# Will this change to a Trainium2 kernel pass its check?

The kernel runs 3 model parts in a row (loftr, citri, dsdec) on the 8 cores of one Trainium2 chip. It is written with Tile and Bass and kept as a source tree under src/, which a build step joins into one file. The check builds it, runs it in the instruction-level simulator with the race detector on, and compares the outputs with a reference. The source before the change passes.

## The change

~~~diff
--- a/src/common/stream.py
+++ b/src/common/stream.py
@@ -1,4 +1,5 @@
 from src.common.kernel import RING
+SHORT = dict(max_dma_last_dim=1024)
 def run(k, first, loads):
     sp = k.nc.sync
     for i, (out, src, credits) in enumerate(loads, first):
@@ -6,7 +7,7 @@
             sp.wait_ge(k.ring[i % RING], 16 * (i // RING))
         for sem, value in credits:
             sp.wait_ge(sem, value)
-        sp.dma_start(out=out, in_=src).then_inc(k.ring[i % RING], 16)
+        sp.dma_start(out=out, in_=src, **({} if len(out.shape) > 2 and out.shape[-1] > 512 else SHORT)).then_inc(k.ring[i % RING], 16)
 PIECES = 4
 def pieces(load):
     out, src, credits = load
--- a/src/dsdec/context.py
+++ b/src/dsdec/context.py
@@ -1,5 +1,4 @@
 from src.common import stream
-from src.common.gemm import product
 from src.dsdec.plan import WUV
 def context(k, n, t, blocks, ready):
     nc, a = k.nc, k.a
@@ -18,19 +17,20 @@
             ins.then_inc(k.pe, 1)
             n = n._replace(pe=n.pe + 1)
     return n
-def copies(k, n, pe):
-    for h, (engine, copy, sem) in enumerate(((k.nc.scalar, k.nc.scalar.copy, k.act), (k.nc.vector, k.nc.vector.tensor_copy, k.dve))):
-        engine.wait_ge(k.pe, pe - 1 + h)
-        copy(k.a.ctxT[:, 2 * h:2 * h + 2, :].rearrange("p c n -> p (c n)"), k.a.f32(h)[:, 0:192]).then_inc(sem, 1)
-    return n._replace(act=n.act + 1, dve=n.dve + 1)
-def mix(k, n, mark):
+def copied(k, n, h, pe):
+    engine, copy, sem = ((k.nc.scalar, k.nc.scalar.copy, k.act), (k.nc.vector, k.nc.vector.tensor_copy, k.dve))[h]
+    engine.wait_ge(k.pe, pe)
+    copy(k.a.ctxT[:, 2 * h:2 * h + 2, :].rearrange("p c n -> p (c n)"), k.a.f32(h)[:, 0:192]).then_inc(sem, 1)
+    return n._replace(**({"dve": n.dve + 1} if h else {"act": n.act + 1}))
+def mix(k, n, act, dve, mark):
     nc, a = k.nc, k.a
-    for b in range(4):
-        stream.wait(nc.tensor, k, WUV + b)
-    nc.tensor.wait_ge(k.act, n.act)
-    nc.tensor.wait_ge(k.dve, n.dve)
-    for h in range(16):
-        ins = product(k, a.f32(2)[:, h * 6:h * 6 + 6], ((a.wuv[c][:, h * 128:h * 128 + 128], a.ctxT[:, c, h:96:16]) for c in range(4)))
+    for c in range(4):
+        stream.wait(nc.tensor, k, WUV + c)
+        if c % 2 == 0:
+            nc.tensor.wait_ge(*((k.dve, dve) if c else (k.act, act)))
+        for h in range(16):
+            ins = nc.tensor.matmul(a.f32(2)[:, h * 6:h * 6 + 6], a.wuv[c][:, h * 128:h * 128 + 128], a.ctxT[:, c, h:96:16],
+                                   start=c == h == 0, stop=c == 3, skip_group_check=True)
     ins.then_inc(k.pe, 1)
     nc.vector.wait_ge(k.pe, n.pe + 1)
     nc.vector.tensor_copy(a.mixs[:].rearrange("p h b -> p (h b)"), a.f32(2)[:, 0:96]).then_inc(mark, 1)
--- a/src/dsdec/latent.py
+++ b/src/dsdec/latent.py
@@ -32,8 +32,8 @@
     return n._replace(pe=n.pe + 2, act=n.act + 2, dve=n.dve + 2)
 def back(k, n, dve):
     k.nc.tensor.wait_ge(k.dve, dve)
-    transposes.turn(k, 3, ((k.a.newT[:, c, :], c * 128) for c in range(4))).then_inc(k.pe, 1)
+    transposes.turn(k, 2, ((k.a.newT[:, c, :], c * 128) for c in range(4))).then_inc(k.pe, 1)
     k.nc.vector.wait_ge(k.pe, n.pe + 1)
-    k.nc.vector.tensor_copy(k.a.latn[:], k.a.bf(3)[0:6, 0:512]).then_inc(k.dve, 1)
+    k.nc.vector.tensor_copy(k.a.latn[:], k.a.bf(2)[0:6, 0:512]).then_inc(k.dve, 1)
     return n._replace(pe=n.pe + 1, dve=n.dve + 1)
 
--- a/src/dsdec/plan.py
+++ b/src/dsdec/plan.py
@@ -7,7 +7,7 @@
     "wuv3 wo3 wgate wupg "
 )
 PROJECT = (
-    "ones5 wo3 mixall "
+    "ones5 wo3 mixall wupg "
 )
 MLP = (
     "wdown3 ones5 oall x3 xn xnq vc3 xg2 ones11 eps r4 wgate wupg gt ut tt "
--- a/src/dsdec/vectors.py
+++ b/src/dsdec/vectors.py
@@ -34,8 +34,7 @@
         for i in range(3):
             k.nc.vector.memset(a.whose[32 * i:32 * i + 32, t, 3 * t + i:3 * t + i + 1], 1.0).then_inc(k.dve, 1)
     return n._replace(dve=n.dve + 7, pool=n.pool + 2)
-def pad(k, n, w, pe=0):
-    k.nc.gpsimd.wait_ge(k.pe, pe)
+def pad(k, n, w):
     k.nc.gpsimd.memset(w[:, :, 352:384], 0.0).then_inc(k.pool, 1)
     return n._replace(pool=n.pool + 1)
 def gains(k, n, w, first, width, *ready):
--- a/src/schedule.py
+++ b/src/schedule.py
@@ -162,11 +162,9 @@
         t = latent.turn(k, n)
         n = p = scores.pack(k, t)
         n = vectors.pad(k, n, k.a.wgate)
-        consts.warm(k, 3, 10)
-        n = y = down.parts(k, down.own(k, n, range(4, 6)), 0)
-        n = down.gated(k, n, range(2), y.pe)
+        n = y = down.parts(k, n, 0)
         n = g = latent.gains(k, n, t.pe)
-        n = down.gated(k, n, range(2, 4), y.pe)
+        n = down.gated(k, n, range(4), y.pe)
         k.nc.tensor.wait_ge(k.act, p.act)
         k.nc.tensor.wait_ge(k.dve, p.dve)
         n = scores.past(k, n, 0, range(2))
@@ -175,31 +173,28 @@
         n = weights.maximum(k, n, 0, u.pe)
         n = scores.new(k, n, key.dve)
         n = b = weights.bias(k, n, 0)
+        n = x = latent.back(k, n, key.dve)
         n = e = weights.powers(k, n, 0, b.dve)
         n = v = scores.past(k, n, 1, range(5))
-        n = down.own(k, n, range(6, 8))
-        n = y = down.parts(k, n, 1)
+        n = down.own(k, n, range(4, 6))
+        n = f = weights.factors(k, n, 0, e.act)
+        n = c = weights.turn(k, n, 0, f.dve)
+        n = y = down.parts(k, down.own(k, n, range(6, 8)), 1)
         stream.run(k, plan3.WUP, load3.up(k, y.pe))
-        n = vectors.pad(k, n, k.a.wupg, y.pe)
         n = weights.maximum(k, n, 1, v.pe)
         n = b = weights.bias(k, n, 1)
-        consts.warm(k, 2, 8)
-        n = f = weights.factors(k, n, 0, e.act)
         n = e = weights.powers(k, n, 1, b.dve)
-        n = c = weights.turn(k, n, 0, f.dve)
-        n = x = latent.back(k, n, key.dve)
-        consts.warm(k, 4, 10)
         n = context.context(k, n, 0, (0, 1), ((k.act, c.act), (k.dve, x.dve)))
-        consts.warm(k, 4, 6)
         n = f = weights.factors(k, n, 1, e.act)
         n = c = weights.turn(k, n, 1, f.dve)
         n = y = down.gated(k, n, range(4, 8), y.pe)
         n = context.context(k, n, 0, (2, 3), ())
         n = context.context(k, n, 1, (0, 1), ((k.dve, c.dve),))
+        n = one = context.copied(k, n, 0, n.pe)
         n = out2.turn(k, n, y.dve, k.mark.y1r)
         n = context.context(k, n, 1, (2, 3), ())
-        n = context.copies(k, n, n.pe)
-        n = context.mix(k, n, k.mark.mixs)
+        n = two = context.copied(k, n, 1, n.pe)
+        n = context.mix(k, n, one.act, two.dve, k.mark.mixs)
         consts.warm(k, 3, 24)
         close(k, n, "attend")
     return n
@@ -230,18 +225,19 @@
         rows.store(k, k.y0[:, :], k.outs[0][:, :])
         send(0)
         with section(k, "project", "34", plan3.PROJECT, ("os", 1, "os")):
+            n = vectors.pad(k, n, a.wupg)
             n = oproj3.oproj(k, n, k.mark.os)
             consts.warm(k, 3, 32)
             close(k, n, "project")
         send(1)
         stream.release(k)
-        with section(k, "mlp", "2356", plan3.MLP, ("hid3", 1, "hid3")):
+        with section(k, "mlp", "2357", plan3.MLP, ("hid3", 1, "hid3")):
             stream.behind(k, 4)
             stream.run(k, plan3.WDOWN, load3.down(k))
-            consts.warm(k, 6, 16)
+            consts.warm(k, 7, 16)
             n = mlp3.norm(k, n)
             n = mlp3.gate(k, n, k.mark.hid3)
-            consts.warm(k, 6, 24)
+            consts.warm(k, 7, 24)
             close(k, n, "mlp")
         with solo(k, "y1", k.y1[:, :], a.y1r[:]):
             rows.landed(k, k.y1, k.far.y1, pieces[1], out2.places(k, k.y1), k.own.y1, (k.mark.y1r, 1), k.mark.y1)
~~~

## Review

The change splits the context copies, moves the latent turn back from bank 3 to bank 2, shifts wupg padding into the project section, changes the mlp warm bank and sets a DMA dimension cap. This read of src/schedule.py asks what the sections list as banks and tiles and how the attend section is ordered.

~~~text
$ cat -n src/schedule.py | sed -n '125,204p'
125	        before = n.act
126	        stream.behind(k, 1)
127	        stream.run(k, plan2.WSQ, [load2.squeeze(k), load3.keys(k), load2.excite(k)])
128	        load3.latent(k)
129	        n = up.run(k, n, False, free=[before - 3 + b for b in range(4)], between=down.rows(k, n, before))
130	        n = cache.copied(k, n._replace(pe=n.pe + 1), 3, two, pe)
131	        n = gate.sums(k, n, k.mark.gate)
132	        m, act = n, n.act
133	        n = down.partial(k, n, range(1), act)
134	        n = gate.squeeze(k, n, k.mark.gate)
135	        n = vectors.gains(k, n, k.a.wkv, 0, 72, (k.small.latent, 16))
136	        n = down.partial(k, n, range(1, 8), act)
137	        close(k, n, "pair")
138	    return n
139	def third(k, n):
140	    a = k.a
141	    with section(k, "gate", "0123456", plan3.GATE, ("kvs", 1, "kvs"), ("qs", 2, "qs")):
142	        stream.behind(k, 2)
143	        stream.run(k, plan3.ROT, load3.third(k))
144	        t = cache.turn_keys(k, n, 5)
145	        n = gate.excite(k, t, lambda n: cache.copy_keys(k, n, 5, t.pe))
146	        n = down.own(k, n, range(4))
147	        n = gate.forward(k, n)
148	        n = q = query3.project(k, n)
149	        n = query3.absorb(k, n, q, k.mark.qs, k.mark.kvs)
150	        n = r = cache.rotary(k, n, 0, 2)
151	        n = cache.rotary(k, n, 1, 0, (k.act, q.act))
152	        n = cache.latents(k, n, 4, (5, 1, (k.mark.qs, 2), (k.mark.qs, 2)))
153	        n = cache.latents(k, n, 5, (3, 2, (k.mark.kvs, 1), (k.dve, r.dve)))
154	        n = cache.rotary(k, n, 2, 4)
155	        close(k, n, "gate")
156	    return n
157	def fourth(k, n):
158	    with section(k, "attend", "01234567", plan3.ATTEND, ("mixs", 1, "mixs"), ("begun1", 1, "y1r")):
159	        k.nc.gpsimd.nop().then_inc(k.mark.begun1, 1)
160	        stream.behind(k, 3)
161	        stream.run(k, plan3.WUV + 1, load3.fourth(k))
162	        t = latent.turn(k, n)
163	        n = p = scores.pack(k, t)
164	        n = vectors.pad(k, n, k.a.wgate)
165	        consts.warm(k, 3, 10)
166	        n = y = down.parts(k, down.own(k, n, range(4, 6)), 0)
167	        n = down.gated(k, n, range(2), y.pe)
168	        n = g = latent.gains(k, n, t.pe)
169	        n = down.gated(k, n, range(2, 4), y.pe)
170	        k.nc.tensor.wait_ge(k.act, p.act)
171	        k.nc.tensor.wait_ge(k.dve, p.dve)
172	        n = scores.past(k, n, 0, range(2))
173	        n = key = latent.sums(k, n, g)
174	        n = u = scores.past(k, n, 0, range(2, 5))
175	        n = weights.maximum(k, n, 0, u.pe)
176	        n = scores.new(k, n, key.dve)
177	        n = b = weights.bias(k, n, 0)
178	        n = e = weights.powers(k, n, 0, b.dve)
179	        n = v = scores.past(k, n, 1, range(5))
180	        n = down.own(k, n, range(6, 8))
181	        n = y = down.parts(k, n, 1)
182	        stream.run(k, plan3.WUP, load3.up(k, y.pe))
183	        n = vectors.pad(k, n, k.a.wupg, y.pe)
184	        n = weights.maximum(k, n, 1, v.pe)
185	        n = b = weights.bias(k, n, 1)
186	        consts.warm(k, 2, 8)
187	        n = f = weights.factors(k, n, 0, e.act)
188	        n = e = weights.powers(k, n, 1, b.dve)
189	        n = c = weights.turn(k, n, 0, f.dve)
190	        n = x = latent.back(k, n, key.dve)
191	        consts.warm(k, 4, 10)
192	        n = context.context(k, n, 0, (0, 1), ((k.act, c.act), (k.dve, x.dve)))
193	        consts.warm(k, 4, 6)
194	        n = f = weights.factors(k, n, 1, e.act)
195	        n = c = weights.turn(k, n, 1, f.dve)
196	        n = y = down.gated(k, n, range(4, 8), y.pe)
197	        n = context.context(k, n, 0, (2, 3), ())
198	        n = context.context(k, n, 1, (0, 1), ((k.dve, c.dve),))
199	        n = out2.turn(k, n, y.dve, k.mark.y1r)
200	        n = context.context(k, n, 1, (2, 3), ())
201	        n = context.copies(k, n, n.pe)
202	        n = context.mix(k, n, k.mark.mixs)
203	        consts.warm(k, 3, 24)
204	        close(k, n, "attend")
~~~

Those lines show that the attend section holds banks 0 to 7 and lists mixs and begun1, with the old order of lines 162 to 204. This read asks where section and close come from and which banks the earlier sections list.

~~~text
$ cat -n src/schedule.py | sed -n '1,80p'
1	from src.citri import conv, down, gate, pair, up
2	from src.citri import load as load2
3	from src.citri import norm as norm2
4	from src.citri import out as out2
5	from src.citri import plan as plan2
6	from src.common import consts, exchange, rows, stream
7	from src.common.kernel import START
8	from src.common.sections import close, section, solo
9	from src.dsdec import cache, context, final, latent, scores, vectors, weights
10	from src.dsdec import down as down3
11	from src.dsdec import load as load3
12	from src.dsdec import mlp as mlp3
13	from src.dsdec import oproj as oproj3
14	from src.dsdec import plan as plan3
15	from src.dsdec import query as query3
16	from src.loftr import kv, load, mlp, norm, oproj, out, query, state
17	from src.loftr import plan as plan1
18	def first(k):
19	    with section(k, "state", "01234567", plan1.STATE, ("state", 4, "ssend"), ("taps", 1, "vc2")):
20	        load.start(k)
21	        n = consts.fixed(k, START)
22	        n = kv.counts(k, state.blank(k, n))
23	        k.nc.tensor.wait_ge(k.dve, 1)
24	        consts.warm(k, 3, 38)
25	        n = g = norm.gains(k, n)
26	        consts.warm(k, 3, 8)
27	        n = s = norm.stats(k, n, 0)
28	        n = r = norm.rows(k, n, 0, s.act)
29	        consts.warm(k, 3, 24)
30	        n, ready = norm.blocks(k, n, 0, r.pe, g.act)
31	        n = load2.taps(k, n, k.mark.taps)
32	        n = s = norm.stats(k, n, 1)
33	        n = p = kv.first(k, n, 0, ready)
34	        n = u = norm.rows(k, n, 1, s.act)
35	        n = m = kv.low(k, n, 0, p.pe)
36	        n, ready = norm.blocks(k, n, 1, u.pe, g.act)
37	        n = e = kv.power(k, n, 0, m.dve)
38	        k.nc.tensor.wait_ge(k.pool, 3)
39	        n = p = kv.second(k, n, 0, ready)
40	        n = m = kv.low(k, n, 1, p.pe)
41	        n = kv.keys(k, n, 0, e.act)
42	        n = p = kv.first(k, n, 1)
43	        n = e = kv.power(k, n, 1, m.dve)
44	        n = kv.values(k, n, 0, p.pe)
45	        n = p = kv.second(k, n, 1)
46	        f = n
47	        n = kv.keys(k, n, 1, e.act)
48	        n = kv.values(k, n, 1, p.pe)
49	        consts.warm(k, 5, 4)
50	        kv.state(k, f, 0, k.mark.state)
51	        n = kv.state(k, n, 1, k.mark.state)
52	        n = query.project(k, n)
53	        n = consts.means(k, n)
54	        close(k, n, "state")
55	    return n
56	def between(k, b, bank):
57	    before = []
58	    def wait(n):
59	        before.append(n.pe)
60	        return cache.turned(k, n, b, (bank,))
61	    return wait, lambda n: cache.copied(k, n, b, (bank,), before[0], alone=True)
62	def second(k, n):
63	    a = k.a
64	    with section(k, "dense", "4567", plan1.DENSE + plan2.DENSE, ("begun", 1, "h3 y0r"), ("norm3", 1, "wup", "0123")):
65	        k.nc.sync.wait_ge(k.dve, n.dve - 3)
66	        up, rest = load.weights(k, "w_mup", "w_mdown")
67	        stream.run(k, plan1.WO, [*load.weights(k, "w_o"), load3.cache(k, 0), *stream.pieces(up), load3.cache(k, 1), *stream.pieces(rest)])
68	        n = conv.diagonals(k, n, range(8))
69	        n = down.begin(k, n)
70	        n = state.total(k, n)
71	        n = query.mix(k, n)
72	        m = n
73	        n = oproj.begin(k, n)
74	        n = load.columns(k, n)
75	        n = o = oproj.run(k, n, m.dve)
76	        n = mlp.bias(k, n)
77	        late = []
78	        def more(n, act):
79	            late.extend((n.pe, ((7, 0, (k.act, act), (k.act, n.act - 1)),)))
80	            return cache.turned(k, n, 1, late[1])
~~~

Section entry and close come from src/common/sections.py. This read asks in what order the sections after attend use banks and the stream.

~~~text
$ cat -n src/schedule.py | sed -n '204,262p'
204	        close(k, n, "attend")
205	    return n
206	def run(k):
207	    a = k.a
208	    pieces = [len(rows.sends(places[0])) for places in (out.places(k, k.y0), out2.places(k, k.y1))]
209	    n = first(k)
210	    state.gather(k)
211	    n, *two = second(k, n)
212	    pair.norm(k, lambda arm: rows.arm_sends(k, arm, out.places(k, k.y0), k.far.y0, k.sent.y0, ((k.mark.y0r, 1),)), k.y0[:, :], a.y0r[:])
213	    stream.release(k)
214	    with exchange.together(k.tc, gate.gather(k), *query3.scatter(k)) as send:
215	        n = half(k, n, *two)
216	        send(0)
217	        stream.release(k)
218	        pair.parts(k, n)
219	        n = third(k, n)
220	        send(1, 2)
221	    stream.release(k)
222	    with exchange.together(k.tc, oproj3.gather_mix(k), oproj3.gather_o(k), mlp3.gather_hidden(k), down3.gather(k)) as send:
223	        n = fourth(k, n)
224	        with solo(k, "rows1", k.y1[:, :], a.y1r[:]):
225	            rows.send(k, (out2.places(k, k.y1), k.far.y1, k.sent.y1, ((k.mark.y1r, 1),)))
226	            k.nc.gpsimd.nop().then_inc(k.mark.rows1, 1)
227	        k.tc.no_sync_barrier()
228	        with solo(k, "y0", k.y0[:, :], a.y0r[:]):
229	            rows.landed(k, k.y0, k.far.y0, pieces[0], out.places(k, k.y0), k.own.y0, (k.mark.y0r, 1), k.mark.y0)
230	        rows.store(k, k.y0[:, :], k.outs[0][:, :])
231	        send(0)
232	        with section(k, "project", "34", plan3.PROJECT, ("os", 1, "os")):
233	            n = oproj3.oproj(k, n, k.mark.os)
234	            consts.warm(k, 3, 32)
235	            close(k, n, "project")
236	        send(1)
237	        stream.release(k)
238	        with section(k, "mlp", "2356", plan3.MLP, ("hid3", 1, "hid3")):
239	            stream.behind(k, 4)
240	            stream.run(k, plan3.WDOWN, load3.down(k))
241	            consts.warm(k, 6, 16)
242	            n = mlp3.norm(k, n)
243	            n = mlp3.gate(k, n, k.mark.hid3)
244	            consts.warm(k, 6, 24)
245	            close(k, n, "mlp")
246	        with solo(k, "y1", k.y1[:, :], a.y1r[:]):
247	            rows.landed(k, k.y1, k.far.y1, pieces[1], out2.places(k, k.y1), k.own.y1, (k.mark.y1r, 1), k.mark.y1)
248	        rows.store(k, k.y1[:, :], k.outs[1][:, :], send(2))
249	        with section(k, "down", "14", plan3.DOWN, ("fs", 1, "fs")):
250	            n = down3.down(k, n, k.mark.fs)
251	            consts.warm(k, 1, 30)
252	            close(k, n, "down")
253	        send(3)
254	    with section(k, "final", "0123", plan3.FINAL, *((f"out{q}", 1, f"y2r{q}") for q in range(4))):
255	        for sem, count in ((k.sent.pair, 48), (k.sent.y0, rows.FEW * pieces[0]), (k.sent.y1, rows.FEW * pieces[1])):
256	            k.nc.gpsimd.wait_ge(sem, count)
257	        n = final.total(k, n)
258	        close(k, n, "final")
259	    for q in range(4):
260	        k.nc.scalar.dma_start(out=k.outs[2][:, q * 512:q * 512 + 512], in_=k.a.y2r[q][:])
~~~

Project sits between send(0) and send(1) with banks 3 and 4, mlp with 2356. This read of src/common/sections.py asks what section, close and solo wait for and signal.

~~~text
$ cat -n src/common/sections.py | sed -n '1,70p'
1	CLOSERS = 4
2	def section(k, name, banks, names, *ready):
3	    done = {(getattr(k.fin, name), CLOSERS): k.a.pick(names, banks)} | {(getattr(k.mark, m), value): k.a.pick(*what) for m, value, *what in ready}
4	    return k.tc.tile_critical(name=name, done=done)
5	def solo(k, mark, *tensors):
6	    return k.tc.tile_critical(name=mark, done={(getattr(k.mark, mark), 1): list(tensors)})
7	def close(k, n, name):
8	    for engine, sem, count in ((k.nc.tensor, k.pe, n.pe), (k.nc.scalar, k.act, n.act), (k.nc.vector, k.dve, n.dve), (k.nc.gpsimd, k.pool, n.pool)):
9	        engine.wait_ge(sem, count)
10	        engine.nop().then_inc(getattr(k.fin, name), 1)
~~~

Close makes each of tensor, scalar, vector and gpsimd wait for its own count and then signal the section end. This search asks where in the whole of src the names wupg and wgate are placed, allocated or read.

~~~text
$ grep -rnE 'wupg|wgate\b|WUP\b|max_dma_last_dim' src
src/citri/plan.py:1:WUP, WDOWN, WSQ, WEX = 12, 16, 21, 23
src/citri/up.py:3:from src.citri.plan import WUP
src/citri/up.py:16:        ready = [[(k.dve, dve - 1 + i // 4), stream.landed(k, WUP + b // 4)] if own and o == 0 else [] for i, b in enumerate(ORDER)]
src/schedule.py:87:        stream.run(k, plan2.WUP, [*load2.up(k), *(load3.cache(k, b) for b in range(2, 4))])
src/schedule.py:164:        n = vectors.pad(k, n, k.a.wgate)
src/schedule.py:182:        stream.run(k, plan3.WUP, load3.up(k, y.pe))
src/schedule.py:183:        n = vectors.pad(k, n, k.a.wupg, y.pe)
src/common/arena.py:50:W1C = [("wupg", [128, 16, 384], BF)]
src/common/arena.py:54:W3B = [("wgate", [128, 16, 384], BF), ("hidall", [128, 8, 144], BF), ("fall", [128, 8, 96], BF)]
src/common/rows.py:33:        store = k.nc.sync.dma_start(out=out[i:i + 128, :], in_=every[i:i + 128, :], cond=k.pid == 0, max_dma_last_dim=512)
src/dsdec/mlp.py:5:from src.dsdec.plan import WGATE, WUP
src/dsdec/mlp.py:27:    for w, load, bank in ((a.wgate, WGATE, 2), (a.wupg, WUP, 3)):
src/dsdec/plan.py:1:LAT, WUK, WQ, ROT, WUV, WO, WGATE, WUP, WDOWN = (2, 7, 14, 15, 25, 26), 22, 17, 24, 27, 31, 32, 36, 40
src/dsdec/plan.py:7:    "wuv3 wo3 wgate wupg "
src/dsdec/plan.py:13:    "wdown3 ones5 oall x3 xn xnq vc3 xg2 ones11 eps r4 wgate wupg gt ut tt "
src/dsdec/load.py:20:    return [*(values(k, b) for b in range(1, 4)), o, *columns_of(k, k.a.wgate, "gate")]
src/dsdec/load.py:22:    return columns_of(k, k.a.wupg, "up", (k.pe, pe))
~~~

Lines 50 and 54 of src/common/arena.py list wupg and wgate with their shapes. This read asks which tensors share their regions.

~~~text
$ cat -n src/common/arena.py | sed -n '1,80p'
1	from src.common.ops import BF, F32
2	BASE, END = 16640, 229344
3	BANKS = 8
4	def lay(base, *items):
5	    out = {}
6	    for name, shape, dtype in items:
7	        size = 4 if dtype == F32 else 2
8	        for n in shape[1:]:
9	            size *= n
10	        out[name] = (base, shape, dtype)
11	        base += -(-size // 32) * 32
12	    return out, base
13	CONST = [
14	    ("ident", [128, 128], BF), ("ones5", [128, 128], BF), ("ones10", [128, 128], BF), ("ones11", [128, 128], BF),
15	    ("e0", [128, 184], BF), ("edge", [128, 4], F32), ("eps", [128, 4], F32), ("brow", [128, 4, 512], BF),
16	    ("vr1", [8, 128], BF), ("vr1b", [20, 128], BF), ("vc1", [128, 28], F32), ("vr2", [88, 128], BF), ("vr2b", [57, 128], BF), ("vc2", [128, 145], F32),
17	    ("vr3", [36, 128], BF), ("vc3", [128, 36], F32), ("turn", [64, 64], BF),
18	    ("whose", [96, 2, 6], BF), ("cs", [64, 2], F32), ("csb", [64, 2], BF),
19	]
20	ACT1 = [
21	    ("x", [128, 2, 512], BF), ("xh", [128, 2, 512], BF), ("st1", [128, 2, 6], F32), ("mv1", [128, 2, 2], F32), ("rs1", [128, 2], F32),
22	    ("hT", [128, 4, 192], BF), ("neg", [128, 2, 512], F32), ("ek", [128, 2, 512], BF), ("kk", [128, 2, 512], BF), ("vv", [128, 2, 4, 129], BF),
23	    ("ssend", [128, 4, 65], BF), ("sall", [128, 8, 260], BF), ("sn", [128, 4, 128], BF), ("sd", [128, 4, 128], BF),
24	    ("qT", [128, 4, 184], BF), ("mixT", [128, 4, 184], BF), ("x1b", [128, 4, 184], BF), ("c1", [128, 4, 184], BF), ("c1q", [128, 4, 184], BF),
25	    ("mu1", [128, 184], F32), ("rs2", [128, 184], F32), ("h2", [128, 4, 185], BF), ("gb1", [128, 8], F32), ("hid1", [128, 8, 184], BF),
26	]
27	KEEP = [("y0c", [128, 4, 184], BF), ("y0o", [128, 4, 128], BF), ("y0r", [128, 2, 512], BF)]
28	ACT2 = [
29	    ("ub", [128, 8, 128], BF), ("c2", [128, 8, 128], BF), ("c2q", [128, 8, 128], BF), ("mu2", [128, 128], F32), ("rs3", [128, 128], F32),
30	    ("h3", [128, 8, 129], BF), ("gb2", [128, 8], F32), ("h3p", [128, 8, 129], BF),
31	    ("hid2", [128, 8, 2, 132], BF), ("pat", [128, 14], BF), ("precv", [128, 8, 128], BF), ("ysb", [128, 8], BF),
32	    ("e2s", [128, 121], BF), ("e2r", [128, 8, 121], BF), ("sq", [128, 4], F32), ("sqb", [128, 1], BF), ("gl", [128, 3, 8], F32),
33	    ("y1T", [128, 8, 128], BF), ("y1r", [128, 1024], BF),
34	]
35	ACT3 = [
36	    ("x3f", [128, 8, 48], F32), ("x3", [128, 8, 48], BF), ("x3q", [128, 8, 48], BF), ("r3", [128, 48], F32), ("r3c", [48, 1], F32),
37	    ("qn", [128, 2, 48], BF), ("qr", [64, 2, 48], BF), ("qs", [128, 8, 10, 6], BF), ("qall", [128, 8, 10, 6], BF), ("qpad", [128, 5, 6, 32], BF),
38	    ("kvs", [48, 72], BF), ("kvall", [6, 8, 72], BF), ("latn", [6, 512], BF), ("lsq", [128, 24], BF), ("newg", [128, 4, 6], F32), ("lrs", [128, 6], F32), ("krt", [64, 6], BF),
39	    ("newT", [128, 5, 6], BF), ("P", [96, 2, 512], BF), ("smx", [96, 2, 6], F32), ("sown", [96, 2, 3], F32), ("snew", [96, 2], F32), ("dg", [96, 2, 96], BF), ("PT", [128, 2, 4, 96], BF), ("pn", [96, 2, 6], BF), ("PTn", [6, 2, 96], BF), ("ctxT", [128, 4, 96], BF),
40	    ("y2T", [128, 16, 48], BF), *((f"y2r{q}", [48, 512], BF) for q in range(4)), ("rotT", [64, 6, 512], BF),
41	]
42	PSEND = [("psend", [128, 8, 128], BF)]
43	ACT3B = [
44	    ("mixs", [128, 16, 6], BF), ("mixall", [128, 8, 96], BF), ("os", [128, 2, 48], BF), ("oall", [128, 8, 96], BF),
45	    ("xn", [128, 16, 48], F32), ("xnq", [128, 16, 48], BF), ("xg2", [128, 16, 48], BF), ("r4", [128, 48], F32),
46	    ("gt", [128, 3, 48], F32), ("tt", [128, 3, 48], F32), ("ut", [128, 3, 48], F32), ("hid3", [128, 3, 48], BF), ("fs", [128, 96], BF),
47	]
48	W1 = [("wk", [128, 4, 512], BF), ("wv", [128, 4, 512], BF), ("wq", [128, 4, 512], BF), ("wo", [128, 4, 512], BF)]
49	W1B = [("wdown", [128, 8, 1024], BF)]
50	W1C = [("wupg", [128, 16, 384], BF)]
51	W2 = [("wmup", [128, 4, 1024], BF), ("wmdown", [128, 8, 512], BF)]
52	W2B = [(f"wuv{b}", [128, 2048], BF) for b in range(4)]
53	W3 = [("wup", [128, 8, 1024], BF)]
54	W3B = [("wgate", [128, 16, 384], BF), ("hidall", [128, 8, 144], BF), ("fall", [128, 8, 96], BF)]
55	W4 = [(f"latT{b}", [128, 4, 512], BF) for b in range(3)]
56	DIAG = [("diag", [128, 8, 11, 128], BF)]
57	DIAGB = [*((f"latT{b}", [128, 4, 512], BF) for b in range(3, 6)), ("wo3", [128, 16, 256], BF)]
58	LATE = [("wdown3", [128, 24, 256], BF)]
59	OWN = [("wq3", [128, 16, 384], BF), ("wsq", [128, 8, 128], BF), ("wex", [128, 1024], BF), *((f"lat{b}", [128, 4, 512], BF) for b in range(6)),
60	       ("rot", [128, 6, 4, 64], BF),
61	       ("wkv", [128, 16, 72], BF), ("wuk", [128, 4, 2, 128], BF), ("wukT", [128, 2, 512], BF)]
62	def plan():
63	    spots, marks = {}, {}
64	    def put(mark, base, items, room=None):
65	        got, end = lay(base, *items)
66	        assert room is None or end <= base + room, (mark, end - base, room)
67	        spots.update(got)
68	        marks[mark] = end
69	        return end
70	    a = put("const", BASE, CONST)
71	    b = max(put("act1", a, ACT1), put("act3", a, ACT3))
72	    c = put("keep", b, KEEP)
73	    d = put("act2", c, ACT2)
74	    put("psend", spots["c2"][0], PSEND, 2048)
75	    put("act3b", c, ACT3B, 12832)
76	    e = put("w1", d, W1)
77	    put("w1b", d, W1B, e - d)
78	    put("w1c", d, W1C, e - d)
79	    f = put("w2", e, W2)
80	    put("w2b", e, W2B, f - e)
~~~

The arena puts wupg and wdown at one base (lines 77 and 78), so a wupg write must wait for the wdown readers. The hazards are bank 2, shared by latent.back, the context mix, and wupg padding against load and readers. This read of src/dsdec/latent.py asks what banks latent.back and gains use.

~~~text
$ cat -n src/dsdec/latent.py | sed -n '1,45p'
1	from src.common.gemm import product
2	from src.common.ops import AF, OP, spread
3	from src.common import transposes
4	from src.dsdec.config import VEC
5	def turn(k, n):
6	    kv = k.a.kvall[:].rearrange("b r c -> b (r c)")
7	    transposes.turn(k, 0, ((kv[:, c * 128:min(c * 128 + 128, 576)], c * 6) for c in range(5))).then_inc(k.pe, 1)
8	    return n._replace(pe=n.pe + 1)
9	def gains(k, n, pe):
10	    nc, a = k.nc, k.a
11	    nc.scalar.wait_ge(k.pe, pe)
12	    nc.scalar.activation(out=a.lsq[:], in_=a.bf(0)[:, 0:24], func=AF.Square).then_inc(k.act, 1)
13	    nc.vector.wait_ge(k.act, n.act + 1)
14	    lat = a.bf(0)[:, 0:24].rearrange("p (c b) -> p c b", c=4)
15	    nc.vector.tensor_tensor(a.newg[:], lat, spread(a.vc3[:, VEC["g_c"]:VEC["g_c"] + 4], 2, 6), OP.mult).then_inc(k.dve, 1)
16	    nc.vector.tensor_copy(a.krt[:], a.bf(0)[0:64, 24:30]).then_inc(k.dve, 1)
17	    return n._replace(act=n.act + 1, dve=n.dve + 2)
18	def sums(k, n, g):
19	    nc, a = k.nc, k.a
20	    nc.tensor.wait_ge(k.act, g.act)
21	    product(k, a.f32(1)[:, 0:6], ((a.ones5[:], a.lsq[:, c * 6:c * 6 + 6]) for c in range(4))).then_inc(k.pe, 1)
22	    nc.tensor.wait_ge(k.dve, g.dve)
23	    nc.tensor.matmul(a.f32(2)[0:64, 0:6], a.turn[:], a.krt[:], start=True, stop=True).then_inc(k.pe, 1)
24	    nc.scalar.wait_ge(k.pe, n.pe + 1)
25	    nc.scalar.activation(out=a.lrs[:], in_=a.f32(1)[:, 0:6], func=AF.Ln, bias=a.eps[:, 1:2]).then_inc(k.act, 1)
26	    nc.scalar.wait_ge(k.act, n.act + 1)
27	    nc.scalar.activation(out=a.lrs[:], in_=a.lrs[:], func=AF.Exp, scale=-0.5).then_inc(k.act, 1)
28	    nc.vector.wait_ge(k.pe, n.pe + 2)
29	    nc.vector.tensor_copy(a.newT[0:64, 4, :], a.f32(2)[0:64, 0:6]).then_inc(k.dve, 1)
30	    nc.vector.wait_ge(k.act, n.act + 2)
31	    nc.vector.tensor_tensor(a.newT[:, 0:4, :], a.newg[:], spread(a.lrs[:], 1, 4), OP.mult).then_inc(k.dve, 1)
32	    return n._replace(pe=n.pe + 2, act=n.act + 2, dve=n.dve + 2)
33	def back(k, n, dve):
34	    k.nc.tensor.wait_ge(k.dve, dve)
35	    transposes.turn(k, 3, ((k.a.newT[:, c, :], c * 128) for c in range(4))).then_inc(k.pe, 1)
36	    k.nc.vector.wait_ge(k.pe, n.pe + 1)
37	    k.nc.vector.tensor_copy(k.a.latn[:], k.a.bf(3)[0:6, 0:512]).then_inc(k.dve, 1)
38	    return n._replace(pe=n.pe + 1, dve=n.dve + 1)
~~~

Bank 2 of latent.back is last read by the vector copy at latent.py line 29, before the counts that back waits for at line 34. This read of src/dsdec/weights.py asks which bank turn uses, on which engines, and which counts it waits for.

~~~text
$ cat -n src/dsdec/weights.py | sed -n '1,75p'
1	from src.common import softmax
2	from src.dsdec.config import SCALE
3	from src.dsdec.scores import span
4	def maximum(k, n, t, pe):
5	    return softmax.maximum(k, n, span(k, t), k.a.smx[:, t, :], pe)
6	def bias(k, n, t):
7	    return softmax.bias(k, n, k.a.snew[:, t:t + 1], k.a.smx[:, t, :], SCALE)
8	def powers(k, n, t, dve):
9	    return softmax.powers(k, n, span(k, t), k.a.P[:, t, :], k.a.snew[:, t:t + 1], k.a.smx[:, t, :], SCALE, dve)
10	def factors(k, n, t, act):
11	    a = k.a
12	    return softmax.factors(k, n, a.smx[:, t, :], act, (a.dg[:, t, :], a.ident[0:96, 0:96]), (a.pn[:, t, :], a.whose[:, t, :]))
13	def turn(k, n, t, dve):
14	    nc, a = k.nc, k.a
15	    bank = a.f32(2 + t)
16	    nc.tensor.wait_ge(k.dve, dve)
17	    for j in range(4):
18	        nc.tensor.matmul(bank[:, j * 96:j * 96 + 96], a.P[:, t, j * 128:j * 128 + 128], a.dg[:, t, :], start=True, stop=True)
19	    nc.tensor.matmul(bank[0:6, 384:480], a.pn[:, t, :], a.ident[0:96, 0:96], start=True, stop=True).then_inc(k.pe, 1)
20	    engine, copy, sem = ((nc.scalar, nc.scalar.copy, k.act), (nc.vector, nc.vector.tensor_copy, k.dve))[t]
21	    engine.wait_ge(k.pe, n.pe + 1)
22	    copy(a.PT[:, t].rearrange("p j c -> p (j c)"), bank[:, 0:384]).then_inc(sem, 1)
23	    copy(a.PTn[:, t, :], bank[0:6, 384:480]).then_inc(sem, 1)
24	    return n._replace(pe=n.pe + 1, **({"dve": n.dve + 2} if t else {"act": n.act + 2}))
~~~

weights.turn at lines 15 to 19 writes bank 2 + t, so bank 2 for t = 0, after its own wait. This print of src/common/softmax.py asks which engine, tile and count each of maximum, bias, powers and factors uses.

~~~text
$ grep -rnE . src/common/softmax.py
1:from src.common.ops import AF, AX, OP
2:def maximum(k, n, src, stats, pe):
3:    k.nc.vector.wait_ge(k.pe, pe)
4:    k.nc.vector.reduce_max(stats[:, 0:1], src, AX.X).then_inc(k.dve, 1)
5:    return n._replace(dve=n.dve + 1)
6:def bias(k, n, apart, stats, scale):
7:    k.nc.vector.wait_ge(k.dve, n.dve)
8:    k.nc.vector.tensor_scalar(stats[:, 1:2], stats[:, 0:1], apart, -scale, OP.max, OP.mult).then_inc(k.dve, 1)
9:    return n._replace(dve=n.dve + 1)
10:def powers(k, n, src, out, apart, stats, scale, dve):
11:    act = k.nc.scalar
12:    act.wait_ge(k.dve, dve)
13:    act.activation(out=out, in_=src, func=AF.Exp, scale=scale, bias=stats[:, 1:2], accum_out=stats[:, 2:3]).then_inc(k.act, 1)
14:    act.activation(out=stats[:, 3:4], in_=apart, func=AF.Exp, scale=scale, bias=stats[:, 1:2]).then_inc(k.act, 1)
15:    return n._replace(act=n.act + 2)
16:def factors(k, n, stats, act, diagonal, own):
17:    v = k.nc.vector
18:    v.wait_ge(k.act, act)
19:    v.tensor_tensor(stats[:, 4:5], stats[:, 2:3], stats[:, 3:4], OP.add).then_inc(k.dve, 1)
20:    v.wait_ge(k.dve, n.dve + 1)
21:    v.reciprocal(stats[:, 5:6], stats[:, 4:5]).then_inc(k.dve, 1)
22:    v.wait_ge(k.dve, n.dve + 2)
23:    v.tensor_scalar(diagonal[0], diagonal[1], stats[:, 5:6], None, OP.mult).then_inc(k.dve, 1)
24:    v.tensor_scalar(own[0], own[1], stats[:, 5:6], stats[:, 3:4], OP.mult, OP.mult).then_inc(k.dve, 1)
25:    return n._replace(dve=n.dve + 4)
~~~

The softmax lines show vector and scalar order carried by counts. This read of src/citri/down.py lines 36 to 69 asks which banks parts, own, gated write and read and with what waits.

~~~text
$ cat -n src/citri/down.py | sed -n '36,84p'
36	def partial(k, n, blocks, act):
37	    nc, a = k.nc, k.a
38	    for i, o in enumerate(blocks):
39	        out = a.f32(o % 4)[:, 0:128]
40	        if o >= 4:
41	            nc.tensor.wait_ge(k.act, act + o - 3)
42	        product(k, out, ((block(a.wdown, i, o), a.hid2[:, i, 1, 0:128]) for i in range(8))).then_inc(k.pe, 1)
43	        at = VEC["b_down"] + o
44	        bias = a.vc2[:, at:at + 1]
45	        (nc.scalar if o < 5 else nc.vector).wait_ge(k.pe, n.pe + i + 1)
46	        if o < 5:
47	            nc.scalar.activation(out=a.psend[:, o, :], in_=out, func=AF.Identity, bias=bias).then_inc(k.act, 1)
48	        else:
49	            nc.vector.tensor_scalar(a.psend[:, o, :], out, bias, None, OP.add).then_inc(k.dve, 1)
50	    late = sum(o >= 5 for o in blocks)
51	    return n._replace(pe=n.pe + len(blocks), act=n.act + len(blocks) - late, dve=n.dve + late)
52	OWN = (6, 5)
53	def own(k, n, blocks):
54	    for o in blocks:
55	        out = k.a.f32(OWN[o // 4])[:, o % 4 * 128:o % 4 * 128 + 128]
56	        product(k, out, ((block(k.a.wdown, i, o), k.a.hid2[:, i, 0, 0:128]) for i in range(8)), start=o % 4 == 0, stop=False, shared=True)
57	    return n
58	def parts(k, n, h):
59	    a = k.a
60	    k.nc.tensor.wait_ge(k.pair.parts, HALF)
61	    k.nc.tensor.matmul(a.f32(OWN[h]), a.ident[:], a.precv[:, 4 * h:4 * h + 4, :], start=False, stop=True, skip_group_check=True).then_inc(k.pe, 1)
62	    return n._replace(pe=n.pe + 1)
63	def gated(k, n, blocks, pe):
64	    a = k.a
65	    k.nc.vector.wait_ge(k.pe, pe)
66	    for o in blocks:
67	        src = a.f32(OWN[o // 4])[:, o % 4 * 128:o % 4 * 128 + 128]
68	        k.nc.vector.scalar_tensor_tensor(a.y1T[:, o, :], src, a.gl[:, 2, o:o + 1], a.y0o[:, o % 4, :], OP.mult, OP.add).then_inc(k.dve, 1)
69	    return n._replace(dve=n.dve + len(blocks))
~~~

Own and parts write banks 6 and 5 (lines 52 to 62). This print of src/dsdec/load.py asks whether column loads touch columns 352 to 384.

~~~text
$ grep -rnE . src/dsdec/load.py
1:from src.common import stream
2:def cache(k, b):
3:    return k.a.lat[b][:], k.ins["dsdec_lat_past"][b].rearrange("(p j) c -> p j c", p=128), ()
4:def columns_of(k, tile, name, *credits):
5:    return stream.pieces((tile[:, :, 0:352], k.ins["dsdec_w_" + name].rearrange("(b p) c -> p b c", p=128), credits))
6:def values(k, b):
7:    return k.a.wuv[b][:], k.ins["dsdec_w_uv"].rearrange("(b p) h e -> p b (h e)", p=128)[:, b], ()
8:def keys(k):
9:    return k.a.wuk[:], k.ins["dsdec_w_uk"].rearrange("(b p) h e -> p b h e", p=128), ()
10:def rotary(k):
11:    return k.a.rot[:], k.ins["dsdec_rot_past"].rearrange("b (p j) c -> p b j c", p=128), ()
12:def queries(k):
13:    return stream.pieces((k.a.wq3[:], k.ins["dsdec_w_q"].rearrange("(b p) c -> p b c", p=128), ()))
14:def latent(k):
15:    k.nc.sync.dma_start(out=k.a.wkv[:], in_=k.ins["dsdec_w_kv"].rearrange("(b p) c -> p b c", p=128)).then_inc(k.small.latent, 16)
16:def third(k):
17:    return [rotary(k), *(cache(k, b) for b in range(4, 6)), values(k, 0)]
18:def fourth(k):
19:    o = k.a.wo3[:], k.ins["dsdec_w_o"].rearrange("(b p) c -> p b c", p=128), ()
20:    return [*(values(k, b) for b in range(1, 4)), o, *columns_of(k, k.a.wgate, "gate")]
21:def up(k, pe):
22:    return columns_of(k, k.a.wupg, "up", (k.pe, pe))
23:def down(k):
24:    w = k.ins["dsdec_w_down"].rearrange("(r i) c -> i r c", r=8)
25:    t = k.a.wdown3[:].rearrange("p (r o) c -> p r o c", o=3)
26:    return [*((t[:, :, o, :], w[128 * o:128 * o + 128], ()) for o in range(2)), (t[0:96, :, 2, :], w[256:352], ())]
~~~

src/dsdec/load.py shows column loads in 0 to 352, and the diff shows pad in src/dsdec/vectors.py writing columns 352 to 384, so these bytes are disjoint. The banks and counts of out2.turn between the two context copies are still open. This search prints src/citri/out.py.

~~~text
$ grep -rnE . src/citri/out.py
1:def turn(k, n, dve, mark):
2:    nc, a = k.nc, k.a
3:    nc.tensor.wait_ge(k.dve, dve)
4:    for b in range(8):
5:        ins = nc.tensor.transpose(a.bf(6)[:, b * 128:b * 128 + 128], a.y1T[:, b, :], a.ident[:])
6:    ins.then_inc(k.pe, 1)
7:    nc.scalar.wait_ge(k.pe, n.pe + 1)
8:    nc.scalar.copy(a.y1r[:], a.bf(6)).then_inc(mark, 1)
9:    return n._replace(pe=n.pe + 1)
10:def places(k, every):
11:    return [[(every[96 + 116 * r:212 + 116 * r, :], k.a.y1r[0:116, :]), (every[12 * r:12 * r + 12, :], k.a.y1r[116:128, :])] for r in range(8)]
~~~

out2.turn copies bank 6 under k.mark rather than k.act. Bank 6 after attend is named in the schedule by the old mlp lines 238 to 244 alone, which the change moves to bank 7. Consts.warm and the section entry code were not read in full.

## Verdict

1. The change caps DMA rows, splits the context copies, reorders mix, moves latent.back to bank 2, moves wupg padding into project, and moves mlp's warm bank from 6 to 7.
2. Bank 2: latent.sums is read at latent.py line 29 before key.dve, which back awaits; back's copy precedes factors on vector, and weights.turn awaits f.dve. The bank 2 hazard is closed.
3. Mix: blocks 0 and 1 of ctxT wait for one.act, 2 and 3 for two.dve. One start at c=h=0 marks the bank, as down.py line 56 already does; each column stops at c=3. The mix hazard is closed on those lines.
4. wdown under wupg (arena lines 77, 78): own stands before parts(1) on tensor, and the load awaits its count. Padding writes columns 352 to 384, loads 0 to 352. PROJECT now names wupg, so the sections likely order padding after attend and before mlp; Tile's entry code was not visible.
5. The risk that weighs most: out.py line 8 signals a mark, not k.act. Formerly the later scalar context copy let close cover that read of bank 6. The mlp section no longer names or warms bank 6, and later sections use 1, 4 and 0 to 3; y1r has its own mark. This risk is closed.
6. DMA cap: the semaphore still gains 16; the library code stayed unread, so this is open but light.

Forecast: passes.

## The check

~~~text
tile_stack_loftr_citri_dsdec.py: 49 modules, 1749 lines
Relative error of output 0 in the simulator: 2.839e-03
Relative error of output 1 in the simulator: 3.354e-03
Relative error of output 2 in the simulator: 4.728e-03
1 passed
~~~

## What the pass rests on

The run passed with three outputs close to the reference, so the forecast of a pass held. In the new mix the wait for the vector copy stands between blocks 1 and 2. This read asks how those lines stand in the changed src/dsdec/context.py.

~~~text
$ cat -n src/dsdec/context.py | sed -n '18,40p'
18	            n = n._replace(pe=n.pe + 1)
19	    return n
20	def copied(k, n, h, pe):
21	    engine, copy, sem = ((k.nc.scalar, k.nc.scalar.copy, k.act), (k.nc.vector, k.nc.vector.tensor_copy, k.dve))[h]
22	    engine.wait_ge(k.pe, pe)
23	    copy(k.a.ctxT[:, 2 * h:2 * h + 2, :].rearrange("p c n -> p (c n)"), k.a.f32(h)[:, 0:192]).then_inc(sem, 1)
24	    return n._replace(**({"dve": n.dve + 1} if h else {"act": n.act + 1}))
25	def mix(k, n, act, dve, mark):
26	    nc, a = k.nc, k.a
27	    for c in range(4):
28	        stream.wait(nc.tensor, k, WUV + c)
29	        if c % 2 == 0:
30	            nc.tensor.wait_ge(*((k.dve, dve) if c else (k.act, act)))
31	        for h in range(16):
32	            ins = nc.tensor.matmul(a.f32(2)[:, h * 6:h * 6 + 6], a.wuv[c][:, h * 128:h * 128 + 128], a.ctxT[:, c, h:96:16],
33	                                   start=c == h == 0, stop=c == 3, skip_group_check=True)
34	    ins.then_inc(k.pe, 1)
35	    nc.vector.wait_ge(k.pe, n.pe + 1)
36	    nc.vector.tensor_copy(a.mixs[:].rearrange("p h b -> p (h b)"), a.f32(2)[:, 0:96]).then_inc(mark, 1)
37	    return n._replace(pe=n.pe + 1)
~~~

Lines 27 to 33 show the wait on k.dve before block 2 as the order for ctxT blocks 2 and 3 in mix, since line 28 waits for weights and not for ctxT. The question is whether the run names a race on ctxT when that wait alone is removed.

The wait on k.dve before c=2 in mix (context.py lines 29 and 30) guards ctxT blocks 2 and 3: the vector engine copies them from bank 1 at line 23, and the tensor engine reads them at line 32. The wait on k.act covers the scalar copy of blocks 0 and 1, not the vector copy. Without the vector wait nothing read orders the copy before the matmuls for c=2 and c=3, so the race detector should report a write of ctxT by vector against a read by tensor, though the 32 matmuls ahead likely keep the values right.

~~~diff
--- a/src/dsdec/context.py
+++ b/src/dsdec/context.py
@@ -26,7 +26,7 @@
     nc, a = k.nc, k.a
     for c in range(4):
         stream.wait(nc.tensor, k, WUV + c)
-        if c % 2 == 0:
+        if c == 0:
             nc.tensor.wait_ge(*((k.dve, dve) if c else (k.act, act)))
         for h in range(16):
             ins = nc.tensor.matmul(a.f32(2)[:, h * 6:h * 6 + 6], a.wuv[c][:, h * 128:h * 128 + 128], a.ctxT[:, c, h:96:16],
~~~

data race: the race detector should report RaceCondition on ctxT, between the vector engine's tensor_copy at line 23 and the tensor engine's matmul at line 32 of src/dsdec/context.py.

~~~text
tile_stack_loftr_citri_dsdec.py: 49 modules, 1749 lines
E   concourse.bass_interp.WorkerRaceCondition: Worker process crashed during simulation: 1 (exit code 1), 2 (exit code 1), 3 (exit code 1), 4 (exit code 1), 5 (exit code 1), 6 (exit code 1), 7 (exit code 1), 8 (exit code 1)
E   Worker 1 raised bass_rust.RaceCondition: Single-core race (core 0)
E   READ(timed_kernel/ctxT_164) without proper synchronization with prior op WRITE(timed_kernel/ctxT_164) which is DVE instruction #187, but this READ is only synchronized with DVE instructions through #186.
E   Prior Instruction I-4944 : DVE TensorCopy wait:S[at_pe]>=108 out=[dt.bfloat16@timed_kernel/ctxT_164_set+192:[[384, 128], [1, 192]]] in=[dt.float32@bank1_set:[[512, 128], [1, 192]]]  update:S[at_dve]++1 layer=timed_kernel
E   Current Instruction I-4981 :  PE Matmult wait:S[ring5]>=64 out=[dt.float32@bank2_set:[[512, 128], [1, 6]]] in=[dt.bfloat16@timed_kernel/ctxT_164_set+192:[[384, 128], [16, 6]], dt.bfloat16@timed_kernel/wuv2_217_set:[[2048, 128], [1, 128]]] start_tensor_calc=False stop_tensor_calc=False tile_size=(128, 128) tile_position=(0, 0)  layer=timed_kernel
E   Prior WRITE AP: PhysicalAccessPattern(ap=[[384, 128], [1, 192]], offset=192, dtype=dt.bfloat16, dynamic_ap_info=None, memref='timed_kernel/ctxT_164', memsetref='timed_kernel/ctxT_164_set', shape_register=None, bass_ap=None)
E   Current READ AP: PhysicalAccessPattern(ap=[[384, 128], [16, 6]], offset=192, dtype=dt.bfloat16, dynamic_ap_info=None, memref='timed_kernel/ctxT_164', memsetref='timed_kernel/ctxT_164_set', shape_register=None, bass_ap=None)
E   Shadow view of prior WRITE:1884
E   Shadow view of current READ:1887
E   Prior Instruction Traceback:
E     File "test_sim_stack_loftr_citri_dsdec.py", line 1161, in test_tile_stack_loftr_citri_dsdec
E       _rtest()
E     File "test_sim_stack_loftr_citri_dsdec.py", line 867, in test_tile_stack_loftr_citri_dsdec
E       _ret = tile_stack_loftr_citri_dsdec_kernel(tc, ins, outs)
E     File "src/main.py:9, in tile_stack_loftr_citri_dsdec_kernel
E       schedule__run(common_kernel__Kernel(tc, ins, outs))
E     File "src/schedule.py:218, in schedule__run
E       n = schedule__fourth(k, n)
E     File "src/schedule.py:196, in schedule__fourth
E       n = two = dsdec_context__copied(k, n, 1, n.pe)
E     File "src/dsdec/context.py:23, in dsdec_context__copied
E       copy(k.a.ctxT[:, 2 * h:2 * h + 2, :].rearrange("p c n -> p (c n)"), k.a.f32(h)[:, 0:192]).then_inc(sem, 1)
E   Current Instruction Traceback:
E     File "test_sim_stack_loftr_citri_dsdec.py", line 1161, in test_tile_stack_loftr_citri_dsdec
E       _rtest()
E     File "test_sim_stack_loftr_citri_dsdec.py", line 867, in test_tile_stack_loftr_citri_dsdec
E       _ret = tile_stack_loftr_citri_dsdec_kernel(tc, ins, outs)
E     File "src/main.py:9, in tile_stack_loftr_citri_dsdec_kernel
E       schedule__run(common_kernel__Kernel(tc, ins, outs))
E     File "src/schedule.py:218, in schedule__run
E       n = schedule__fourth(k, n)
E     File "src/schedule.py:197, in schedule__fourth
E       n = dsdec_context__mix(k, n, one.act, two.dve, k.mark.mixs)
E     File "src/dsdec/context.py:32, in dsdec_context__mix
E       ins = nc.tensor.matmul(a.f32(2)[:, h * 6:h * 6 + 6], a.wuv[c][:, h * 128:h * 128 + 128], a.ctxT[:, c, h:96:16],
E   caused by RuntimeError: in instruction I-4981: OpDebugInfo(OpDebugInfoData { op_name: None, tensorizer_id: None, filename: Some("tile_stack_loftr_citri_dsdec.py"), lineno: Some(775), bass_funcname: Some("dsdec_context__mix"), kernel_name: Some("test_tile_stack_loftr_citri_dsdec:timed_kernel"), 
E   (The other workers' errors are in this exception's `raised`, and on stderr.)
1 failed
~~~

## Why

In src/dsdec/context.py, the changed mix takes the blocks of ctxT in turn: the tensor engine waits on k.act before block 0 and on k.dve before block 2, so the vector copy of blocks 2 and 3 precedes the matmuls that read them. That version passed. With the k.dve wait alone removed, worker 1 raised RaceCondition: the matmul at line 32 was synchronized with DVE instructions through #186, while the copy at line 23 was #187. The runs do not isolate the k.act wait, the start flag, the moved attend steps, latent.back's bank 2, the wupg padding, mlp's bank 7 or the DMA cap. In both passing versions, mix waited on k.dve for the vector copy before the first matmul reading ctxT block 2, and the run without that wait failed.

Read before the verdict: src/schedule.py:125-204, src/schedule.py:1-80, src/schedule.py:204-262, src/common/sections.py:1-70, src/common/arena.py:1-80, src/dsdec/latent.py:1-45, src/dsdec/weights.py:1-75, src/citri/down.py:36-84.
